# Will this change to a Trainium2 kernel pass its check?

The kernel runs 3 model parts in a row (pythia, gemma, granited) on the 8 cores of one Trainium2 chip. It is written with Tile and Bass and kept as a source tree under src/, which a build step joins into one file. The check builds it, runs it in the instruction-level simulator with the race detector on, and compares the outputs with a reference. The source before the change passes.

## The change

~~~diff
--- a/src/gemma/plan.py
+++ b/src/gemma/plan.py
@@ -30,13 +30,13 @@
     "xT_first": area(188.5, 4.5, "p_out", "g_attn"),
     "small": area(198.5, 8.25, "g_attn", "r1e"),
     "hid0": area(152.5, 4.5, "g_mid", "r0e"),
-    "hid1": area(157, 4.5, "g_mid", "r1c"),
+    "hid1": area(157, 4.5, "g_mid", "r1d"),
     "w_gu1": area(77.5, 27, "g_up"),
     "w_gu2": area(27, 27, "g_up", "g_rows"),
     "w_down0": area(0, 10.25, "g_up", "r0c"),
     "w_down1": area(10.25, 10.25, "g_up", "r0e"),
-    "w_down2": area(104.5, 10.25, "g_up", "r0e"),
-    "w_down3": area(114.75, 10.25, "g_up", "r1c"),
+    "w_down2": area(104.5, 10.25, "g_up", "r1d"),
+    "w_down3": area(114.75, 10.25, "g_up", "r1d"),
     "recv0": area(82.5, 4.5, "g_down", "r2e"),
     "recv1": area(58.5, 4.5, "g_rows", "r2e"),
     "recv2": area(63, 4.5, "r0b", "r1e"),
--- a/src/granited/plan.py
+++ b/src/granited/plan.py
@@ -5,7 +5,9 @@
 AREAS = {
     "gathered0": area(77.5, 5, "r0b", "r1a"),
     "gathered1": area(8, 5, "r1a", "r2a"),
-    "gathered2": area(104.5, 8, "r1a", "r2e"),
+    "gathered2": area(28.5, 3, "r1a", "r2e"),
+    "gathered3": area(144.5, 1, "r1a", "r2e"),
+    "gathered4": area(152.5, 4, "r1a", "r2e"),
     "table32": area(151.5, 0.75, "g_up", "r2e"),
     "consts": area(72, 5, "g_up", "r2e"),
     "kt": area(127.5, 8.25, "g_down", "r2a"),
@@ -25,8 +27,8 @@
     "r1a": {1: "gu3 136.5 d0 98 d1 24.5 d2 48.5 d3 54", 2: "k0 178.5"},
     "r1b": {2: "k1 147.5 kv 20.5 q0 161.5 q1 77.5"},
     "r1c": {2: "v0 165.5 v1 0"},
-    "r1d": {2: "o0 4 o1 174.5 gu0 114.75"},
-    "r1e": {2: "gu1 182.5 gu2 190.5 gu3 40.5 d0 136.5 d1 140.5 d2 152.5 d3 156.5"},
+    "r1d": {2: "o0 4 o1 174.5"},
+    "r1e": {2: "gu0 114.75 gu1 182.5 gu2 190.5 gu3 40.5 d0 136.5 d1 140.5 d2 104.5 d3 156.5"},
 }
 LAST_USE = {"kv": "a", "q": "a", "v": "b", "o": "c", "gu": "d", "d": "e"}
 def pages(stage):
@@ -44,7 +46,7 @@
             shape = [B, CORES, 256] if name == "last" else [P, CORES, 4 * B if name.startswith("hid") else 2 * B]
             yield name, (f"gathered{n}", shape)
 FIRST = dict(gathered((0, "mix0 xm0 hid0 xa1")))
-REST = dict(gathered((1, "mix1 xm1 hid1 xa2"), (2, "mix2 xm2 hid2 last")))
+REST = dict(gathered((1, "mix1 xm1 hid1 xa2"), (2, "mix2 hid2"), (3, "xm2"), (4, "last")))
 WINDOWS = {
     "gathers0": Spec(FIRST, len(FIRST) + 8, counted=True), "gathers1": Spec(REST, len(REST) + 1, counted=True)
 }
--- a/src/granited/stage_decoder.py
+++ b/src/granited/stage_decoder.py
@@ -15,9 +15,9 @@
 ORDERS = (
     "kv q score r0b open0 L1 soft D11 X10 turn mix r0c L2 tanh D20 D21 X20 D30 D31 X30 input out "
     "r0d L4 D12 D13 X11 D14 D15 X12 gate_up silu r0e L1 D22 D23 D32 D33 D16 down loads_behind L3 exchange_behind "
-    "X21 X31 ahead send D17 X13 D24 D25 X22 D34 D35 X32 next0 next1 next2 next3",
-    "r1a open1 L6 kv q score r1b L4 soft D26 turn mix r1c L2 tanh S1 D27 X23 N1 D36 D37 X33 out r1d L3 S2 w2 N2 w4 "
-    "gate_up exchange_behind F1 silu r1e L7 S3 w2 N3 w12 down ahead send next0 next1 next2 next3 w4",
+    "X21 X31 ahead send D17 X13 next0 next1 next2 next3",
+    "r1a open1 L6 kv q score r1b L4 soft D24 turn mix r1c L2 tanh S1 D25 X22 N1 D34 D35 X32 out r1d L2 D26 D27 X23 "
+    "D36 D37 X33 gate_up exchange_behind F1 silu r1e L8 S2 w2 N2 w12 down ahead send next0 next1 next2 next3 S3 w2 N3",
     "r2a kv exchange_behind F2 F3 q score r2b soft w4 turn mix tanh w18 r2c out w12 r2d gate_up silu stores_behind "
     "Y1 Y2 Y3 w10 r2e down",
 )
~~~

## Review

Nothing has been printed yet beyond the change itself, which changes areas in src/gemma/plan.py and src/granited/plan.py and reorders ORDERS in src/granited/stage_decoder.py. What areas, lifetimes and page tables does src/granited/plan.py set before the change?

~~~text
$ cat -n src/granited/plan.py | sed -n '1,80p'
1	from src.common.arena import area, banks
2	from src.common.exchange import Spec
3	from src.common.names import CORES, P
4	from src.granited.config import B
5	AREAS = {
6	    "gathered0": area(77.5, 5, "r0b", "r1a"),
7	    "gathered1": area(8, 5, "r1a", "r2a"),
8	    "gathered2": area(104.5, 8, "r1a", "r2e"),
9	    "table32": area(151.5, 0.75, "g_up", "r2e"),
10	    "consts": area(72, 5, "g_up", "r2e"),
11	    "kt": area(127.5, 8.25, "g_down", "r2a"),
12	    "small": area(31.5, 9, "r0a", "r2e"),
13	    "products": banks(4, 4, "g_up", "r2e"),
14	    "keys": banks(4, 4, "g_down", "r2e"),
15	    "warming": banks(0, 1, "r1a", "r2e"),
16	}
17	PAGES = {
18	    "g_up": {0: "k0 58.5 k1 54 kv 63 q0 67.5 v0 147.5 v1 20.5 o0 161.5 o1 165.5 gu0 174.5 gu1 182.5 gu2 190.5"},
19	    "g_down": {0: "q1 77.5 d0 98"},
20	    "r0a": {0: "gu3 40.5 d1 24.5 d2 136.5 d3 140.5", 1: "k0 48.5"},
21	    "r0b": {1: "k1 54"},
22	    "r0c": {1: "kv 147.5 q0 20.5"},
23	    "r0d": {1: "q1 161.5 v0 165.5 v1 0 o0 4"},
24	    "r0e": {1: "o1 174.5 gu0 182.5 gu1 190.5 gu2 40.5"},
25	    "r1a": {1: "gu3 136.5 d0 98 d1 24.5 d2 48.5 d3 54", 2: "k0 178.5"},
26	    "r1b": {2: "k1 147.5 kv 20.5 q0 161.5 q1 77.5"},
27	    "r1c": {2: "v0 165.5 v1 0"},
28	    "r1d": {2: "o0 4 o1 174.5 gu0 114.75"},
29	    "r1e": {2: "gu1 182.5 gu2 190.5 gu3 40.5 d0 136.5 d1 140.5 d2 152.5 d3 156.5"},
30	}
31	LAST_USE = {"kv": "a", "q": "a", "v": "b", "o": "c", "gu": "d", "d": "e"}
32	def pages(stage):
33	    for l, words in PAGES[stage].items():
34	        words = words.split()
35	        yield from ((l, key, float(at)) for key, at in zip(words[::2], words[1::2]))
36	for stage in PAGES:
37	    for l, key, at in pages(stage):
38	        tag = key.rstrip("0123456789")
39	        last = (f"r{l - 1}e" if l else "g_down") if tag == "k" else f"r{l}{LAST_USE[tag]}"
40	        AREAS[f"{key}_{l}"] = area(at, 8 if tag == "gu" else 4, stage, last)
41	def gathered(*names_of):
42	    for n, names in names_of:
43	        for name in names.split():
44	            shape = [B, CORES, 256] if name == "last" else [P, CORES, 4 * B if name.startswith("hid") else 2 * B]
45	            yield name, (f"gathered{n}", shape)
46	FIRST = dict(gathered((0, "mix0 xm0 hid0 xa1")))
47	REST = dict(gathered((1, "mix1 xm1 hid1 xa2"), (2, "mix2 xm2 hid2 last")))
48	WINDOWS = {
49	    "gathers0": Spec(FIRST, len(FIRST) + 8, counted=True), "gathers1": Spec(REST, len(REST) + 1, counted=True)
50	}
~~~

The change rewrites two entries of ORDERS. What do the tokens of ORDERS (D, X, L, N, S, F, w, next) do in src/granited/stage_decoder.py?

~~~text
$ cat -n src/granited/stage_decoder.py | sed -n '1,80p'
1	from src.common.handover import Output
2	from src.common.names import BF16
3	from src.common.order import behind, run_script, see_all
4	from src.common.pe import copy_in_turn, transposes
5	from src.granited.attend import mix, scores, softmax, turn
6	from src.granited.config import B, LAYERS
7	from src.granited.mlp import down_proj, gate_up, gather_hid, out_proj
8	from src.granited.project import alloc_keys, prep_keys, project_kv, project_q
9	from src.granited.residual import Residual, first_x
10	LN_EXP, TANH = "natural_log_exp_and_others", "exp_and_others"
11	INPUT = (
12	    "D00 D01 X00 rope D02 D03 X01 D04 D05 X02 D06 D07 X03 keys0 keys1 keys2 keys3 O U1 S0 N0 F0 U2 D10 "
13	    "r0a begin first Y0 L5"
14	)
15	ORDERS = (
16	    "kv q score r0b open0 L1 soft D11 X10 turn mix r0c L2 tanh D20 D21 X20 D30 D31 X30 input out "
17	    "r0d L4 D12 D13 X11 D14 D15 X12 gate_up silu r0e L1 D22 D23 D32 D33 D16 down loads_behind L3 exchange_behind "
18	    "X21 X31 ahead send D17 X13 D24 D25 X22 D34 D35 X32 next0 next1 next2 next3",
19	    "r1a open1 L6 kv q score r1b L4 soft D26 turn mix r1c L2 tanh S1 D27 X23 N1 D36 D37 X33 out r1d L3 S2 w2 N2 w4 "
20	    "gate_up exchange_behind F1 silu r1e L7 S3 w2 N3 w12 down ahead send next0 next1 next2 next3 w4",
21	    "r2a kv exchange_behind F2 F3 q score r2b soft w4 turn mix tanh w18 r2c out w12 r2d gate_up silu stores_behind "
22	    "Y1 Y2 Y3 w10 r2e down",
23	)
24	def begin(L, y):
25	    L.nc.scalar.preload_act_table_set(LN_EXP)
26	    L.tables.take_x(y)
27	    L.residual = Residual(L)
28	def wait_behind(L, engine, inst):
29	    behind(L.tc, engine.nop().ins, inst.ins, "leave the DMA engines to the gather")
30	def open_window(L, n, before):
31	    L.open_window(f"gathers{n}", *before.place(n))
32	    before.use(n, getattr(L, f"gathers{n}"))
33	def out(L, l):
34	    L.x = L.residual.send(f"xm{l}", out_proj(L, l))[:]
35	def send(L, l):
36	    L.x = L.residual.send(f"xa{l + 1}", L.y)[:]
37	def ahead(L):
38	    alloc_keys(L)
39	    L.nc.scalar.preload_act_table_set(LN_EXP)
40	def run(L, before):
41	    alloc_keys(L)
42	    for l, order in enumerate((INPUT + " " + ORDERS[0], *ORDERS[1:])):
43	        stages = {f"r{l}{part}": (lambda stage: lambda: L.arena.enter(stage))(f"r{l}{part}") for part in "abcde"}
44	        run_script(order, {
45	            **stages, **before.words(), "L": lambda n: L.w.some(n),
46	            "loads_behind": lambda: wait_behind(L, L.nc.sync, L.arrived),
47	            "exchange_behind": lambda: wait_behind(L, L.nc.gpsimd, L.arrived),
48	            "stores_behind": lambda: wait_behind(L, L.nc.sync, L.nc.gpsimd.nop()),
49	            "begin": lambda: begin(L, before.y), "open": lambda n: open_window(L, n, before),
50	            "w": lambda *digits: L.consts.warm_up(L.bank("warming"), int("".join(map(str, digits)))),
51	            "keys": lambda n: prep_keys(L, l, n), "next": lambda n: prep_keys(L, l + 1, n),
52	            "rope": lambda: L.tables.rope(L.psum()), "first": lambda: first_x(L),
53	            "kv": lambda: project_kv(L, l), "q": lambda: project_q(L, l), "score": lambda: scores(L, l),
54	            "soft": lambda: softmax(L, l), "turn": lambda: turn(L, l), "mix": lambda: mix(L, l),
55	            "tanh": lambda: L.nc.scalar.preload_act_table_set(TANH), "input": lambda: L.residual.load(L.tables.x_own),
56	            "out": lambda: out(L, l), "gate_up": lambda: gate_up(L, l), "silu": lambda: gather_hid(L, l),
57	            "ahead": lambda: ahead(L), "down": lambda: down_proj(L, l), "send": lambda: send(L, l),
58	        }, nc=L.nc)
59	    see_all(L.tc, L.nc.sync, [*L.stream.seen, *L.exchange.seen])
60	    finish(L, L.residual.last(L.y))
61	def finish(L, res):
62	    nc = L.nc
63	    o = L.small("osb", [B, 128, 2], BF16)
64	    for t in range(2):
65	        ps = L.ring("products", [B, 128], BF16)
66	        transposes(nc, [(ps[:], res[:, 32 * t : 32 * t + 32])], L.ident[:])
67	        copy_in_turn(nc, t + 1)(o[:, :, t], ps[:])
68	    y = Output(L, L.gather("last", o[:].rearrange("b q t -> b (q t)"), "o"))
69	    y.store(slice(None), y.tile[:].rearrange("b r n -> b (r n)"), by_all=True, queue=nc.scalar)
70	    L.exchange.settle()
~~~

The change alters the ends of hid1, w_down2 and w_down3. Which areas does src/gemma/plan.py set, with offsets and stages?

~~~text
$ cat -n src/gemma/plan.py | sed -n '1,80p'
1	from src.common.arena import area, banks
2	from src.common.exchange import Spec
3	from src.common.names import CORES, P
4	from src.gemma.config import DS, NCH, TC
5	AREAS = {
6	    "w_k": area(97.5, 4.5, "p_out", "g_attn"),
7	    "w_v": area(102, 4.5, "p_out", "g_attn"),
8	    "w_q": area(106.5, 9, "p_out", "g_attn"),
9	    "w_o": area(115.5, 9, "p_out", "g_mid"),
10	    "rotary": area(124.5, 2, "p_out", "g_mid"),
11	    "gain_row": area(152.5, 4.5, "p_out", "g_attn"),
12	    "gain_a": area(157, 4.5, "p_out", "g_attn"),
13	    "kv_all": area(161.5, 4, "p_out", "g_mid"),
14	    "x_rows": area(165.5, 2.25, "p_out", "g_mid"),
15	    "tables": area(167.75, 4, "p_out", "g_mid"),
16	    "sums": area(171.75, 2.75, "p_out", "r1e"),
17	    "w_gu0": area(0, 27, "g_attn", "g_mid"),
18	    "recv_o": area(27, 18, "g_attn", "g_mid"),
19	    "part_o": area(45, 9, "g_attn", "g_mid"),
20	    "xT": area(57.5, 13.5, "g_attn"),
21	    "qT": area(71, 2, "g_attn", "g_mid"),
22	    "kT": area(73, 2, "g_attn", "g_mid"),
23	    "kv_mine": area(75, 2, "g_attn", "g_mid"),
24	    "h2T0": area(127.5, 9, "g_attn", "g_up"),
25	    "h2T1": area(136.5, 9, "g_attn", "g_rows"),
26	    "act": area(145.5, 2, "g_attn", "g_rows"),
27	    "a_work": area(174.5, 14, "g_attn", "g_mid"),
28	    "q_work": area(193, 4, "g_attn", "g_mid"),
29	    "junk": area(147.5, 5, "g_attn"),
30	    "xT_first": area(188.5, 4.5, "p_out", "g_attn"),
31	    "small": area(198.5, 8.25, "g_attn", "r1e"),
32	    "hid0": area(152.5, 4.5, "g_mid", "r0e"),
33	    "hid1": area(157, 4.5, "g_mid", "r1c"),
34	    "w_gu1": area(77.5, 27, "g_up"),
35	    "w_gu2": area(27, 27, "g_up", "g_rows"),
36	    "w_down0": area(0, 10.25, "g_up", "r0c"),
37	    "w_down1": area(10.25, 10.25, "g_up", "r0e"),
38	    "w_down2": area(104.5, 10.25, "g_up", "r0e"),
39	    "w_down3": area(114.75, 10.25, "g_up", "r1c"),
40	    "recv0": area(82.5, 4.5, "g_down", "r2e"),
41	    "recv1": area(58.5, 4.5, "g_rows", "r2e"),
42	    "recv2": area(63, 4.5, "r0b", "r1e"),
43	    "recv3": area(67.5, 4.5, "r0b", "r1e"),
44	    "part": area(87, 7, "g_down", "r1e"),
45	    "o_mine": area(169.5, 2.25, "g_down", "r2e"),
46	    "work": area(94, 3.75, "g_down", "r1e"),
47	    "y1_3": area(13, 4.5, "r1a", "r2e"),
48	    "acc": banks(0, 4, "p_out", "g_up"),
49	    "turned": banks(4, 2, "p_out", "g_up"),
50	    "short": banks(6, 2, "p_out", "g_up"),
51	    "gate": banks(6, 2, "g_up", "g_rows"),
52	    "up": banks(4, 2, "g_up", "g_rows"),
53	    "acc_beside": banks(0, 2, "g_down", "r2b"),
54	    "turned_beside": banks(2, 1, "g_down", "r2b"),
55	    "short_beside": banks(3, 1, "g_down", "r2b"),
56	}
57	SCRATCH = {
58	    "junk": {"junk": 1}, "q_work": {"by_cos": 1, "by_sin": 1, "rotated": 4},
59	    "a_work": {
60	        "s": 2, "prob": 2, "probT": 2, "mix_mine": 2, "yg": 2, "junk_y": 1, "h2": 1, "h2_left": 1, "x1t": 3,
61	        "neg_max": 3, "sums": 3, "inv": 3, "st": 4, "su": 4, "r1": 4, "r2": 4,
62	    },
63	}
64	WINDOWS = {
65	    "pair": Spec({
66	        "kv_all": ("kv_all", [P, NCH, 2, 2, TC]),
67	        "x_rows": ("x_rows", [P, NCH, DS]),
68	    }, arrivals=2 * NCH, counted=True),
69	    "rows": Spec({
70	        "recv_o": ("recv_o", [P, NCH, CORES, DS]),
71	        "h2T0": ("h2T0", [P, NCH // 2, CORES, DS]),
72	        "h2T1": ("h2T1", [P, NCH // 2, CORES, DS]),
73	    }, arrivals=3 * NCH, counted=True),
74	    "end0": Spec({"recv0": ("recv0", [P, CORES, DS])}, 5, counted=True),
75	    "end1": Spec({"recv1": ("recv1", [P, CORES, DS])}, 6, counted=True),
76	}
~~~

The plan lines gave areas with start and end stages, but not what an end stage means. How does src/common/arena.py place areas and check overlaps, and what does entering a stage do?

~~~text
$ cat -n src/common/arena.py | sed -n '1,80p'
1	from itertools import combinations
2	from typing import NamedTuple
3	import concourse.bass as bass
4	from src.common.names import F32, P, size_of
5	KB = 1024
6	SBUF_BYTES = 831 * 256
7	BANK = 2048
8	PSUM_BYTES = 8 * BANK
9	DMA_ALIGN = 256
10	class Area(NamedTuple):
11	    start: int
12	    size: int
13	    first: str
14	    last: str
15	    banks: bool = False
16	    def meets(self, other):
17	        return self.start < other.start + other.size and other.start < self.start + self.size
18	def area(start_kb, size_kb, first, last=None):
19	    return Area(int(start_kb * KB), int(size_kb * KB), first, last or first)
20	def banks(start, count, first, last=None):
21	    return Area(start * BANK, count * BANK, first, last or first, banks=True)
22	class Arena:
23	    def __init__(self, tc, stages, plans):
24	        self.tc, self.order = tc, {stage: n for n, stage in enumerate(stages)}
25	        self.areas = {(owner, name): a for owner, plan in plans.items() for name, a in plan.items()}
26	        self.now, self.stage = 0, stages[0]
27	        self.check()
28	    def check(self):
29	        for who, a in self.areas.items():
30	            assert a.start + a.size <= (PSUM_BYTES if a.banks else SBUF_BYTES), f"area {who} ends too high"
31	        sbuf = {who: a for who, a in self.areas.items() if not a.banks}
32	        for (x, a), (y, b) in combinations(sbuf.items(), 2):
33	            together = self.order[a.first] <= self.order[b.last] and self.order[b.first] <= self.order[a.last]
34	            assert not (together and a.meets(b)), (
35	                f"areas {x} and {y} are live together and share bytes; free then: "
36	                + str(self.free(max(a.first, b.first, key=self.order.get)))
37	            )
38	    def free(self, stage):
39	        n, at, gaps = self.order[stage], 0, []
40	        live = [a for a in self.areas.values() if not a.banks and self.order[a.first] <= n <= self.order[a.last]]
41	        for a in sorted(live) + [Area(SBUF_BYTES, 0, stage, stage)]:
42	            if a.start > at:
43	                gaps.append((at / KB, (a.start - at) / KB))
44	            at = max(at, a.start + a.size)
45	        return gaps
46	    def __enter__(self):
47	        self._sb = self.tc.tile_pool(name="arena", bufs=1)
48	        self._ps = self.tc.tile_pool(name="banks", bufs=1, space=bass.MemoryType.PSUM)
49	        self.sb, self.ps = self._sb.__enter__(), self._ps.__enter__()
50	        return self
51	    def __exit__(self, *args):
52	        self._ps.__exit__(*args)
53	        self._sb.__exit__(*args)
54	    def enter(self, stage):
55	        assert self.order[stage] >= self.now, stage
56	        self.now, self.stage = self.order[stage], stage
57	    def tile(self, owner, name, shape, dtype, at, bufs):
58	        a = self.areas[owner, name]
59	        assert self.order[a.first] <= self.now <= self.order[a.last], f"{owner}'s area {name} is not live"
60	        slot = -(-size_of(shape, dtype) // BANK) * BANK if a.banks else size_of(shape, dtype)
61	        assert at + bufs * slot <= a.size, f"{owner}'s area {name} is too small"
62	        place = f"{owner}_{name}_{at}"
63	        pool = self.ps if a.banks else self.sb
64	        return pool.tile(list(shape), dtype, name=place, tag=place, bufs=bufs, offset=a.start + at)
65	class Places:
66	    def __init__(self, arena, owner):
67	        self.arena, self.owner, self.shelves = arena, owner, {}
68	    def place(self, area, shape, dtype, at=0, bufs=1):
69	        assert at % 32 == 0, (area, at)
70	        return self.arena.tile(self.owner, area, shape, dtype, at, bufs)
71	    def bank(self, area, shape=(P, 512), dtype=F32, n=0):
72	        return self.arena.tile(self.owner, area, shape, dtype, n * BANK, 1)
73	    def ring(self, area, shape, dtype=F32):
74	        return self.arena.tile(self.owner, area, shape, dtype, 0, self.arena.areas[self.owner, area].size // BANK)
75	    def shelf(self, area):
76	        if area not in self.shelves:
77	            self.shelves[area] = Shelf(self, area)
78	        return self.shelves[area]
79	class Shelf:
80	    def __init__(self, places, area):
~~~

The lines of src/granited/stage_decoder.py showed that D, X, N, S, F, U, O and Y words come from before.words(), not from that file. Where are those words and their functions defined?

~~~text
$ grep -rnE 'def words|"D"|"X"|"N"|"S"|"F"|"U"|"Y"|def run_script|def some|def behind|def see_all' src
src/gemma/stage_down.py:65:    def words(self):
src/gemma/stage_down.py:68:            "D": step(project_down), "X": step(exchange_piece), "S": step(sum_rows), "N": step(row_norm),
src/gemma/stage_down.py:69:            "F": step(finish), "Y": step(store), "O": step(open_second), "U": step(run_later),
src/common/stream.py:69:    def some(self, n):
src/common/order.py:3:def run_script(script, table, *args, bulk=iter(()), nc=None):
src/common/order.py:18:def behind(tc, later, earlier, why):
src/common/order.py:22:def see_all(tc, engine, done):
src/common/exchange.py:86:    def behind_arrival(self, reader):
~~~

The window Specs in both plan files were printed, with counted=True and mapping names to tiles, but not how they are used. How does src/common/exchange.py build a Spec, its tiles and its counts, and order reuse?

~~~text
$ cat -n src/common/exchange.py | sed -n '1,80p'
1	from typing import NamedTuple
2	import concourse.bass as bass
3	from concourse.libnrt import PhysicalAddress, get_dma_mask_from_physical, logical_to_physical_core_id
4	from src.common.names import CORES, ENG, GROUP
5	from src.common.order import no_dep
6	GATHER = "R p f -> S p R f"
7	SCATTER = "R p S f -> S p R f"
8	RING = 64
9	IN_FLIGHT = 6
10	DMA_ENGINES = 16
11	class Spec(NamedTuple):
12	    buffers: dict
13	    arrivals: int
14	    counted: bool = False
15	    @property
16	    def slots(self):
17	        return self.arrivals + (IN_FLIGHT if self.counted else 0)
18	class Exchange:
19	    def __init__(self, tc):
20	        self.tc, self.nc = tc, tc.nc
21	        self.sent = []
22	        self.seen = []
23	        self.windows = 0
24	    def open(self, name, buffers, slots, counted=False):
25	        self.windows += 1
26	        return Window(self, name, buffers, slots, counted)
27	    def settle(self, left=0):
28	        while len(self.sent) > left:
29	            self.wait_sent(0)
30	    def settle_key(self, key):
31	        for i in reversed(range(len(self.sent))):
32	            if self.sent[i][4] == key:
33	                self.wait_sent(i)
34	    def wait_sent(self, i):
35	        window, slot, n, source, _ = self.sent.pop(i)
36	        window.cc.wait_inc(slot, n, acquire_for_writing=[source], block_collective=True)
37	        window.free_sent.append(slot)
38	class Window:
39	    def __init__(self, exchange, name, buffers, slots, counted):
40	        self.exchange, self.counted = exchange, counted
41	        every = [b[:] for b in buffers]
42	        sems = RING if exchange.windows == 1 else slots
43	        with exchange.tc.collective(replica_groups=GROUP, sems=sems, shared_outs=every, stream=name) as cc:
44	            cc.wait_entry_barrier(synchronizes=every)
45	        self.cc, self.free, self.free_sent = cc, list(cc.sems)[-slots:], []
46	    def slot(self):
47	        return self.free.pop(0)
48	    def sent_slot(self):
49	        if not self.counted:
50	            return None
51	        self.exchange.settle(IN_FLIGHT - 1)
52	        return self.free_sent.pop() if self.free_sent else self.slot()
53	    def gather(self, out, in_, pattern, key=None, **sizes):
54	        self._broadcast("repeat", out, in_, pattern, key, sizes)
55	    def scatter(self, out, in_, pattern, key=None, **sizes):
56	        self._broadcast("rearrange", out, in_, pattern, key, sizes)
57	    def _broadcast(self, form, out, in_, pattern, key, sizes):
58	        sent, recv = self.sent_slot(), self.slot()
59	        inc = self.cc.remote_dma_broadcast_einops(
60	            out, in_, remote_sem=recv, local_sem=sent, sizes=sizes or None, **{form: pattern}
61	        )
62	        self.exchange.seen.append(self.cc.wait_inc(recv, inc, acquire=[out]).ins)
63	        if self.counted:
64	            n = self.exchange.nc.gpsimd.remote_dma_broadcast_local_sem_inc
65	            self.exchange.sent.append((self, sent, n, in_, key))
66	        else:
67	            self.exchange.seen.append(self.cc.last_trigger.ins)
68	    def send(self, moves_of, engines, out, source, arrivals, key=None):
69	        sent, recv = self.sent_slot(), self.slot()
70	        ends = set()
71	        for arm in self.exchange.tc.SwitchCoreId([ENG.Pool], n=128):
72	            rank = arm.logical % CORES
73	            moves = moves_of(rank)
74	            self.cc.remote_dma_fused(transfers_to(arm, moves, recv.sem, engines), local_sem=sent)
75	            ends.add(len(moves) * engines)
76	            if arrivals(rank):
77	                self.cc.wait_inc(recv, arrivals(rank), acquire=[out])
78	        (end,) = ends
79	        self.exchange.sent.append((self, sent, end, source, key))
80	    def to_pair(self, halves, mine):
~~~

The grep showed that src/gemma/stage_down.py lines 65 to 69 map the words D, X, S, N, F, Y, O and U to functions. What does each do, and which slots do D24 to D37, X23, X33 and S3 fill?

~~~text
$ cat -n src/gemma/stage_down.py | sed -n '1,80p'
1	from src.common.handover import Output
2	from src.common.names import ALU, BF16, CORES, F32, P
3	from src.common.norms import square_sum
4	from src.common.pe import accumulate, copy_in_turn
5	from src.gemma.config import DS, MJ, NCH, TC
6	from src.gemma.oproj import power, row_mean, row_sum
7	from src.gemma.stage_up import run_later
8	def project_down(L, c, b):
9	    nc = L.nc
10	    if b % 2 == 0:
11	        L.pieces += 1
12	        L.exchange.settle_key(("part", L.pieces - 6))
13	        L.part[c, b // 2] = L.pieces, L.place("part", [P, 2, DS], BF16, bufs=6)
14	    ps = L.acc([P, DS])
15	    columns = slice(b % 2 * DS, (b % 2 + 1) * DS)
16	    accumulate(nc, ps[:], [(L.hid[c // 2][:, k, c % 2, :], L.w_down[b // 2][:, k, columns]) for k in range(MJ)])
17	    copy_in_turn(nc, b)(L.part[c, b // 2][1][:, b % 2, :], ps[:])
18	def exchange_piece(L, c, n):
19	    number, part = L.part[c, n]
20	    L.layout.scatter(L.end[c], L.t[f"recv{c}"][:, 2 * n : 2 * n + 2, :], part[:], ("part", number))
21	def sum_rows(L, c):
22	    nc = L.nc
23	    L.ps_y2[c] = L.short([P, DS])
24	    L.layout.add_parts(L.ps_y2[c], L.t[f"recv{c}"])
25	    L.st_mine[2, c] = L.shelf("work").tile("ss2", [P, 1], F32, bufs=2)
26	    squares = L.shelf("work").tile("squares", [P, DS], BF16, bufs=2)
27	    square_sum(nc, squares[:], L.ps_y2[c][:], L.st_mine[2, c][:])
28	    L.y2[c] = L.shelf("work").tile("y2", [P, DS], F32, bufs=2)
29	    nc.vector.tensor_tensor(L.y2[c][:], L.ps_y2[c][:], L.gains[:, 2, :], ALU.mult)
30	def row_norm(L, c):
31	    total = row_sum(L, L.st_mine[2, c])
32	    r3 = L.shelf("work").tile("r3", [P, 1], F32, bufs=2)
33	    row_mean(L, r3, total)
34	    power(L, r3)
35	    L.nc.vector.scalar_tensor_tensor(
36	        L.o_mine[:, c, :], L.y2[c][:], r3[:], L.x1[:, c, :], ALU.mult, ALU.add
37	    )
38	def rows_at(L, c):
39	    return (L.y.tile, L.t["recv0"], L.t["recv1"], L.t.get("y1_3"))[c]
40	def finish(L, c):
41	    if c:
42	        L.layout.send_to_root(L.end[c - 1 if c < NCH - 1 else NCH], rows_at(L, c)[:], L.o_mine[:, c, :])
43	    else:
44	        L.layout.gather(L.end[1], rows_at(L, c), L.o_mine[:, c, :])
45	def store(L, c):
46	    tile = rows_at(L, c)
47	    Output(L, tile).store(slice(c * TC, (c + 1) * TC), tile[:].rearrange("t b f -> t (b f)"))
48	def begin(L):
49	    L.beside, L.pieces, L.end = "_beside", 0, {}
50	    L.o_mine = L.place("o_mine", [P, NCH, DS], BF16)
51	    L.exchange.settle()
52	    L.open_window("end0")
53	    L.end[0] = L.end0
54	def open_second(L):
55	    L.arena.enter("g_rows")
56	    L.y = Output.place(L, "y1", [P, CORES, DS])
57	    L.open_window("end1", L.y.tile)
58	    L.end[1] = L.end1
59	class Beside:
60	    def __init__(self, L):
61	        self.L = L
62	    @property
63	    def y(self):
64	        return self.L.y
65	    def words(self):
66	        step = lambda do: lambda *numbers: do(self.L, *numbers)
67	        return {
68	            "D": step(project_down), "X": step(exchange_piece), "S": step(sum_rows), "N": step(row_norm),
69	            "F": step(finish), "Y": step(store), "O": step(open_second), "U": step(run_later),
70	        }
71	    def place(self, n):
72	        names = ("y1_3",) if n else ("recv2", "recv3")
73	        return [self.L.tile(name, [P, CORES, DS], BF16, name) for name in names]
74	    def use(self, n, window):
75	        self.L.end.update({4: window} if n else {2: window, 3: window})
~~~

The grep placed the function some at src/common/stream.py line 69, which the word L calls with a count. How does the stream issue weight loads, in what order, and what bounds the count?

~~~text
$ cat -n src/common/stream.py | sed -n '1,80p'
1	from collections import deque
2	from contextlib import contextmanager
3	from src.common.order import behind
4	LANES = 16
5	PACED = 8
6	class Load:
7	    def __init__(self, key, tiles, moves, pace=0):
8	        self.key, self.moves, self.pace = key, moves, pace
9	        self.tiles = tiles if isinstance(tiles, list) else [tiles]
10	class Stream:
11	    def __init__(self, tc):
12	        self.tc, self.nc = tc, tc.nc
13	        self.ring = deque(tc.alloc_semaphore(f"lane{n}") for n in range(LANES))
14	        self.seen = []
15	    def take(self, n):
16	        lanes = [self.ring[i] for i in range(n)]
17	        self.ring.rotate(-n)
18	        return lanes
19	    @contextmanager
20	    def section(self, name):
21	        done = {}
22	        with self.tc.tile_critical(name=name, done=done) as section:
23	            yield Section(self, done, section)
24	        self.seen.append(section)
25	    def follow(self, owner, loads):
26	        return LoadList(self, owner, loads)
27	    def load(self, queue, out, in_):
28	        self.seen.append(queue.dma_start(out=out, in_=in_).ins)
29	    def hold_section(self, section, inst, why):
30	        behind(self.tc, section, inst.ins, why)
31	class Section:
32	    def __init__(self, stream, done, critical):
33	        self.stream, self.done, self.critical = stream, done, critical
34	        self.count, self.paced, self.turn = {}, None, 0
35	    def issue(self, load):
36	        sp, last = self.stream.nc.sync, {}
37	        if load.pace:
38	            self.paced = self.paced or self.stream.take(PACED)
39	        else:
40	            (lane,) = self.stream.take(1)
41	            if lane in self.count:
42	                sp.wait_ge(lane, self.count[lane])
43	        for out, in_ in load.moves:
44	            if load.pace:
45	                lane = self.paced[self.turn % load.pace]
46	                self.turn += 1
47	            if load.pace and lane in self.count:
48	                sp.wait_ge(lane, self.count[lane])
49	            sp.dma_start(out=out, in_=in_).then_inc(lane, 16)
50	            self.count[lane] = last[lane] = self.count.get(lane, 0) + 16
51	        for lane, count in last.items():
52	            self.done.setdefault((lane, count), []).extend(load.tiles)
53	        return last
54	class LoadList:
55	    def __init__(self, stream, owner, loads):
56	        self.stream, self.owner, self.loads = stream, owner, iter(loads)
57	        self.tiles, self.sections = {}, 0
58	    def issue(self, name, loads):
59	        with self.stream.section(f"{self.owner}_{name}") as section:
60	            for load in loads:
61	                section.issue(load)
62	        self.tiles.update((load.key, load.tiles[0]) for load in loads)
63	        return section.critical
64	    def until(self, key):
65	        loads = []
66	        while not loads or loads[-1].key != key:
67	            loads.append(next(self.loads))
68	        return self.issue(key if isinstance(key, str) else "_".join(map(str, key)), loads)
69	    def some(self, n):
70	        self.sections += 1
71	        return self.issue(f"some{self.sections}", [next(self.loads) for _ in range(n)])
72	    def __getitem__(self, key):
73	        return self.tiles[key]
~~~

src/common/exchange.py lines 22 to 58 showed that a gather takes a receive slot and, in a counted window, a sent slot too, and that tiles are passed to a window as buffers. Where are the two gathers windows, FIRST, REST, pages and the load list used?

~~~text
$ grep -rnE 'FIRST|REST|WINDOWS|PAGES|pages\(|gathers|gathered|\.arrived|LAST_USE|AREAS' src
src/main.py:3:from src.gemma.plan import AREAS as areas_gemma
src/main.py:5:from src.granited.plan import AREAS as areas_granited
src/main.py:7:from src.pythia.plan import AREAS as areas_pythia
src/pythia/plan.py:6:AREAS = {
src/pythia/plan.py:43:WINDOWS = {"out_window": Spec({"got": ("got", [P, NT, D])}, Columns.arrivals(CHUNKS))}
src/schedule.py:14:from src.pythia.plan import WINDOWS
src/schedule.py:24:    pythia, gemma, granited = Layer(program, "pythia", WINDOWS), Gemma(program), Granited(program)
src/gemma/layer.py:5:from src.gemma.plan import SCRATCH, WINDOWS
src/gemma/layer.py:9:        super().__init__(program, "gemma", WINDOWS)
src/gemma/plan.py:5:AREAS = {
src/gemma/plan.py:64:WINDOWS = {
src/gemma/stage_up.py:30:FIRST = [(1, h, i) for h in range(2) for i in range(JG)] + [(2, 0, i) for i in range(JG)]
src/gemma/stage_up.py:66:        gate_up_units(L, "gate_up", FIRST)
src/granited/layer.py:5:from src.granited.plan import WINDOWS
src/granited/layer.py:9:        super().__init__(program, "granited", WINDOWS)
src/granited/layer.py:10:        self.arrived = None
src/granited/layer.py:14:        window = next(w for w, spec in WINDOWS.items() if name in spec.buffers)
src/granited/mlp.py:23:            L.arrived = nc.tensor.nop()
src/granited/mlp.py:42:            L.arrived = L.nc.tensor.nop()
src/granited/project.py:35:    L.arrived = nc.tensor.nop()
src/granited/plan.py:5:AREAS = {
src/granited/plan.py:6:    "gathered0": area(77.5, 5, "r0b", "r1a"),
src/granited/plan.py:7:    "gathered1": area(8, 5, "r1a", "r2a"),
src/granited/plan.py:8:    "gathered2": area(104.5, 8, "r1a", "r2e"),
src/granited/plan.py:17:PAGES = {
src/granited/plan.py:31:LAST_USE = {"kv": "a", "q": "a", "v": "b", "o": "c", "gu": "d", "d": "e"}
src/granited/plan.py:32:def pages(stage):
src/granited/plan.py:33:    for l, words in PAGES[stage].items():
src/granited/plan.py:36:for stage in PAGES:
src/granited/plan.py:37:    for l, key, at in pages(stage):
src/granited/plan.py:39:        last = (f"r{l - 1}e" if l else "g_down") if tag == "k" else f"r{l}{LAST_USE[tag]}"
src/granited/plan.py:40:        AREAS[f"{key}_{l}"] = area(at, 8 if tag == "gu" else 4, stage, last)
src/granited/plan.py:41:def gathered(*names_of):
src/granited/plan.py:45:            yield name, (f"gathered{n}", shape)
src/granited/plan.py:46:FIRST = dict(gathered((0, "mix0 xm0 hid0 xa1")))
src/granited/plan.py:47:REST = dict(gathered((1, "mix1 xm1 hid1 xa2"), (2, "mix2 xm2 hid2 last")))
src/granited/plan.py:48:WINDOWS = {
src/granited/plan.py:49:    "gathers0": Spec(FIRST, len(FIRST) + 8, counted=True), "gathers1": Spec(REST, len(REST) + 1, counted=True)
src/granited/loads.py:5:from src.granited.plan import PAGES, pages
src/granited/loads.py:35:    for stage in PAGES:
(46 lines in all)
~~~

The grep showed L.arrived set in src/granited/mlp.py lines 23 and 42. On what does each of these nops wait, and which exchanges stand before it in the gate_up, gather_hid, out_proj and down_proj steps?

~~~text
$ cat -n src/granited/mlp.py | sed -n '1,60p'
1	from src.common.arena import DMA_ALIGN
2	from src.common.names import ACTF, ALU, BF16, F32
3	from src.common.norms import half_inverse_root_dve
4	from src.common.pe import accumulate, grouped
5	from src.granited.config import B, D, EPS
6	from src.granited.layer import pick_rows
7	from src.granited.residual import sum_squares, take
8	def out_proj(L, l):
9	    y, mix = L.psum(), L.mix
10	    for t in range(2):
11	        accumulate(L.nc, y[:, 32 * t : 32 * t + 32], [
12	            (L.weight(l, "o", j)[:, t::2], mix[:, j // 2, 32 * (j % 2) : 32 * (j % 2) + 32]) for j in range(16)
13	        ])
14	    return y[:, 0:64]
15	def gate_up(L, l):
16	    nc = L.nc
17	    take(L, L.x.rearrange("p m (t b) -> p (m t) b", b=B), 1, l)
18	    gu = L.gu = L.psum()
19	    st = L.small("stm", [128, 8], F32)
20	    columns = lambda i, j: L.w[l, f"gu{i // 4}"][:, :, 512 * (i % 4) + 128 * j : 512 * (i % 4) + 128 * j + 128]
21	    for i in grouped(nc, gu[:, 0:256], 16, lambda i, j: (L.xg[:, i], columns(i, j))):
22	        if i == 0:
23	            L.arrived = nc.tensor.nop()
24	        if i == 6:
25	            pick_rows(L, sum_squares(L), 1.0 / D, st[:, 0:1])
26	            L.rh, L.rr = half_inverse_root_dve(nc, st, EPS)
27	def gather_hid(L, l):
28	    nc, gu = L.nc, L.gu
29	    th = L.small("th", [128, 128], F32)
30	    nc.scalar.activation(th[:], gu[:, 0:128], ACTF.Tanh, scale=L.rh)
31	    ga = L.small("ga", [128, 128], F32)
32	    nc.vector.scalar_tensor_tensor(ga[:], th[:], 1.0, gu[:, 0:128], op0=ALU.add, op1=ALU.mult)
33	    hid = L.small("hid", [128, 128], BF16)
34	    nc.vector.scalar_tensor_tensor(hid[:], ga[:], L.rr, gu[:, 128:256], op0=ALU.mult, op1=ALU.mult)
35	    ht = L.source("ht", [128, 128], BF16, DMA_ALIGN)
36	    nc.vector.transpose(ht[:], hid[:].rearrange("p (f t) -> p t f", t=4))
37	    L.hid = L.gather_rows(f"hid{l}", ht[:], "ht")
38	def down_proj(L, l):
39	    hid, y = L.hid, L.psum()
40	    for t in range(2):
41	        if t:
42	            L.arrived = L.nc.tensor.nop()
43	        accumulate(L.nc, y[:, B * t : B * t + B], [
44	            (
45	                L.weight(l, "d", j)[:, t::2],
46	                hid[:, j // 4, B * (j % 4) : B * (j % 4) + B],
47	            )
48	            for j in range(32)
49	        ])
50	    L.y = y[:, 0:64]
~~~

The grep showed src/granited/loads.py line 35 iterating PAGES. In which order, with which pace and in which tile arrangement are loads issued, and is any load bound to a stage?

~~~text
$ cat -n src/granited/loads.py | sed -n '1,60p'
1	from src.common.names import BF16, P
2	from src.common.stream import Load
3	from src.common.weights import stacked
4	from src.granited.config import LAYERS
5	from src.granited.plan import PAGES, pages
6	PACE = {(0, "k0"): 8, (0, "gu3"): 6, (1, "d2"): 5}
7	def layer_loads(ins, l):
8	    k = ins["k_past"][l].rearrange("(i b) o (h s) e -> (b h) i (o s e)", i=2, h=8)
9	    v = ins["v_past"][l].rearrange("(w c) o (h s) e -> (c h) w (o s e)", c=2, h=64)
10	    o = stacked(ins["w_o"][l])
11	    names = ("w_k", "w_v", "w_q", "w_gate", "w_up", "w_down")
12	    rows = {n: ins[n][l].rearrange("(q m) n -> q (m n)", q=128) for n in names}
13	    one = lambda src: ((2048,), [((slice(None),), src)])
14	    two = lambda a, b: ((2, a.shape[1]), [((0,), a), ((1,), b)])
15	    slots = lambda src: ((8, 256), [((s,), src[:, s]) for s in (slice(0, 4), slice(4, 8))])
16	    cut = lambda n, width=2048: slice(width * n, width * (n + 1))
17	    loads = {"kv": two(rows["w_k"], rows["w_v"])}
18	    loads.update((f"k{n}", one(k[:, n])) for n in range(2))
19	    loads.update((f"q{n}", one(rows["w_q"][:, cut(n)])) for n in range(2))
20	    loads.update((f"d{n}", one(rows["w_down"][:, cut(n)])) for n in range(4))
21	    loads.update((f"gu{n}", two(*(rows[w][:, cut(n)] for w in ("w_gate", "w_up")))) for n in range(4))
22	    for key, src in (("v", v), ("o", o)):
23	        loads.update((f"{key}{n}", slots(src[:, cut(n, 8)])) for n in range(2))
24	    return loads
25	def short_runs(moves):
26	    for out, in_ in moves:
27	        if len(out.shape) > 2:
28	            yield out, in_
29	            continue
30	        out, in_ = (ap.rearrange("p (x y c) -> p y x c", y=2, c=256) for ap in (out, in_))
31	        yield from ((out[:, y], in_[:, y]) for y in range(2))
32	def all_loads(L):
33	    loads = [layer_loads(L.ins, l) for l in range(LAYERS)]
34	    pace = None
35	    for stage in PAGES:
36	        for l, key, _ in pages(stage):
37	            pace = PACE.get((l, key)) or pace
38	            shape, moves = loads[l][key]
39	            t = L.place(f"{key}_{l}", [P, *shape], BF16)
40	            moves = [(t[(slice(None), *where)], src) for where, src in moves]
41	            yield Load((l, key), t, moves if stage == "g_up" else list(short_runs(moves)), pace)
~~~

src/granited/loads.py showed loads issued in PAGES order and placed as they are drawn. What is B, on which the sizes of mix2, xm2 and hid2 depend?

~~~text
$ grep -rnE '\bB\b.*=|CORES.*=' src/granited/config.py
3:B = 32
~~~

The last lines showed B is 32. The moved tiles fit: mix2 1 KB plus hid2 2 KB in 3 KB, xm2 1 KB in 1 KB, last 4 KB in 4 KB. Does the check of the changed kernel agree with the forecast?

## Verdict

1. The change delays D24 to D27, D34 to D37, X22, X23, X32, X33, S2, N2, S3 and N3, keeps hid1 and w_down2/3 to r1d, splits gathered2 and loads gu0_2 in r1e.
2. Bytes: arena.py lines 28 to 37 compare live areas. hid1 ends at 161.5 where q0_2 starts; w_down2 ends at 114.75. gu0_2 (114.75), d2_2 (104.5) and d3_2 (156.5) start in r1e, after r1d. gathered4 (152.5 to 156.5) follows hid0, ended in r0e; gathered3 (144.5) lies above gu3_1; gathered2 (28.5 to 31.5) lies between d1_1 and small. No meeting found.
3. Overwrites: D37 stands before L8, and D17 before open1.
4. Loads: L2 and L8 still total the ten of r1d and r1e, in PAGES order.
5. part: the issue order of pieces is the same, so piece 16 still reuses piece 10, sent by X21; settle_key guards it.
6. Slots: each window keeps its buffers count and spare slots; sent slots return after their wait.
7. Queues: X23 and X33 precede gate_up; exchange_behind waits for gate_up's nop, issued after the first group of its matmuls; xm1 is gathered earlier.
8. Weightiest: N2 now writes o_mine after F1's open send. The slices differ, and the old order already put N3 after F1. The library's source tracking was not read, so this remains open, but a failure is unlikely.

Forecast: passes.

## The check

~~~text
tile_stack_pythia_gemma_granited.py: 50 modules, 2464 lines
Relative error of output 0 in the simulator: 3.907e-03
Relative error of output 1 in the simulator: 6.517e-03
Relative error of output 2 in the simulator: 7.707e-03
1 passed
~~~

## What the pass rests on

The run answered yes: the changed kernel passes. gathered4 now lies on the bytes of hid0, so D17 has to stand before the opening of gathers1 takes effect. Do the Tile pages name program order or a deadlock?

~~~text
$ grep -rnE 'program order|[Dd]eadlock|reorder' docs/trainium-docs/programming-models/02-tile.md
(library or docs, not printed)
~~~

The earlier lines showed only mlp.py's reader of the gathered mix. Which lines in src/granited/attend.py gather mix and set L.mix, so that out_proj on the tensor engine depends on gathers1?

~~~text
$ grep -rnE 'gather|L\.mix|def |source\(' src/granited/attend.py
6:def scores(L, l):
11:def softmax(L, l):
25:def turn(L, l):
43:def mix(L, l):
58:    gather_mix(L, l, mx)
59:def gather_mix(L, l, mx):
61:    mt = L.source("mt", [128, 2, B], BF16, DMA_ALIGN)
72:    L.mix = L.gather(f"mix{l}", mt[:].rearrange("p t b -> p (t b)"), "mt")
~~~

src/granited/attend.py line 72 showed that L.mix comes from the gather mix1. Does the build refuse D17 behind out?

The change puts gathered4 (the tile last) at 152.5 KB, on the bytes of hid0, and open1 makes it a buffer of gathers1 in r1a. This is safe because D17, the last reader of hid0, is written before open1. If D17 stands after out in r1c, the window waits for D17 to release hid0, mix1 waits for the window, out on the tensor engine waits for mix1, and D17 stands behind out on that same engine. The waits then form a cycle. S1 and N1 move along, so that X13 still precedes them.

~~~diff
--- a/src/granited/stage_decoder.py
+++ b/src/granited/stage_decoder.py
@@ -15,8 +15,8 @@
 ORDERS = (
     "kv q score r0b open0 L1 soft D11 X10 turn mix r0c L2 tanh D20 D21 X20 D30 D31 X30 input out "
     "r0d L4 D12 D13 X11 D14 D15 X12 gate_up silu r0e L1 D22 D23 D32 D33 D16 down loads_behind L3 exchange_behind "
-    "X21 X31 ahead send D17 X13 next0 next1 next2 next3",
-    "r1a open1 L6 kv q score r1b L4 soft D24 turn mix r1c L2 tanh S1 D25 X22 N1 D34 D35 X32 out r1d L2 D26 D27 X23 "
+    "X21 X31 ahead send next0 next1 next2 next3",
+    "r1a open1 L6 kv q score r1b L4 soft D24 turn mix r1c L2 tanh D25 X22 D34 D35 X32 out D17 X13 S1 N1 r1d L2 D26 D27 X23 "
     "D36 D37 X33 gate_up exchange_behind F1 silu r1e L8 S2 w2 N2 w12 down ahead send next0 next1 next2 next3 S3 w2 N3",
     "r2a kv exchange_behind F2 F3 q score r2b soft w4 turn mix tanh w18 r2c out w12 r2d gate_up silu stores_behind "
     "Y1 Y2 Y3 w10 r2e down",
~~~

A deadlock is likely: Tile's scheduler should stop the build with a message about a tile slot or release, with the opening of gathers1 waiting for hid0 and D17 on the tensor engine behind out.

~~~text
tile_stack_pythia_gemma_granited.py: 50 modules, 2464 lines
E   concourse.bass_interp.DeadlockException: Deadlock detected!
E   Tile granited_gathered4_0_7729 (needed by I-7731, InstRemoteDMABroadcastHostgenTriggerAnt from src/common/exchange.py:43) is waiting for a slot of tag 'granited_gathered4_0' (without tag= or offset=, a tile's tag is its name) of pool 'arena' (bufs=1); live tiles on the bytes of that tag's free slots: gemma_hid0_0_5064.
E   Tile granited_o0_2_0_8153 (needed by I-9809, InstRemoteWaitInc from src/common/stream.py:22) is waiting for a slot of tag 'granited_o0_2_0' (without tag= or offset=, a tile's tag is its name) of pool 'arena' (bufs=1); live tiles on the bytes of that tag's free slots: granited_o0_1_0_7245.
E   Tile gemma_part_0_8044 (needed by I-8055, InstTensorCopy from src/gemma/stage_down.py:17) is waiting for a slot of tag 'gemma_part_0' (without tag= or offset=, a tile's tag is its name) of pool 'arena' (bufs=6); all of that tag's slots are held by gemma_part_0_7267, gemma_part_0_7296, gemma_part_0_7447, gemma_part_0_7472, gemma_part_0_7498, gemma_part_0_7941.
E   If the tiles on a line above must be live at the same time, raise bufs= for their tag or give some of them another tag.
E   If tiles on the same bytes must be live at the same time, give one of them other bytes, for example with offset= or a larger ring window.
Core 0 deadlocked waiting for tile slot granited_gathered4_0_7729 (space=SB, bytes=524288, tag=Some("granited_gathered4_0_arena_95")) in I-7731
Core 0 deadlocked waiting for tile slot granited_o0_2_0_8153 (space=SB, bytes=524288, tag=Some("granited_o0_2_0_arena_95")) in I-9809
Core 0 deadlocked waiting for tile slot gemma_part_0_8044 (space=SB, bytes=147456, tag=Some("gemma_part_0_arena_95")) in I-8055
Core 0 deadlocked waiting for tile slot gemma_part_0_8044 (space=SB, bytes=147456, tag=Some("gemma_part_0_arena_95")) in I-8067
(cores stuck: [0]; every core's waits and its program are in check.log)
1 failed
~~~

## Why

The change puts gathered4, the area of the tile last, at 152.5 KB, on the bytes of gemma's hid0. D17, the last reader of hid0, is written before open1, and the changed kernel passed. With D17 behind out in r1c, Tile's scheduler stopped the build: gathered4 waited for bytes on which hid0 was still live, while out on the tensor engine reads mix1, a buffer of gathers1. X13, S1 and N1 moved too, and the message also names o0_2 and part, so the run isolates neither D17's move nor a single chain of waits. In the source before the change and in the version that passed, the last readers of the gemma tiles whose bytes the buffers of gathers1 take are written before open1; with D17 written behind out, the build deadlocked.

Read before the verdict: src/granited/plan.py:1-80, src/granited/stage_decoder.py:1-80, src/gemma/plan.py:1-80, src/common/arena.py:1-80, src/common/exchange.py:1-80, src/gemma/stage_down.py:1-80, src/common/stream.py:1-80, src/granited/mlp.py:1-60, src/granited/loads.py:1-60.
